# Will this change to a Trainium2 kernel pass its check?

The kernel runs 3 model parts in a row (vith, minicpm2, bitnet) on the 8 cores of one Trainium2 chip. It is written with Tile and Bass and kept as a source tree under src/, which a build step joins into one file. The check builds it, runs it in the instruction-level simulator with the race detector on, and compares the outputs with a reference. The source before the change passes.

## The change

~~~diff
--- a/src/bitnet/ffn.py
+++ b/src/bitnet/ffn.py
@@ -1,6 +1,7 @@
 from src.common.env import ACT, ALU, BF16, F32, P
 from src.common.mm import accumulate, over
-from src.common.weave import Pause
+from src.common.pipeline import Pipeline
+from src.common.weave import Pause, pe
 from src.bitnet.config import HM, KH, MY_D, MY_HID, TOKENS
 def hidden(env, rings, port, every, rs, weights):
     nc, tile = env.nc, env.arena.tile
@@ -28,9 +29,11 @@
     env.copy(mine[:], pt[:], "dve")
     port.gather(mine[:].rearrange("p k t -> p (k t)"))
 def down(env, ring, hidall, wd, x1):
-    ps = env.arena.bank(ring, [TOKENS, MY_D])
-    yield from accumulate(env, ps[:], over(8 * KH, lambda k: hidall[:, k // KH, (k % KH) * TOKENS : (k % KH + 1) * TOKENS], lambda k: wd[:, k, :]), MY_D)
     y = env.arena.tile("b_y2", [TOKENS, MY_D])
-    env.nc.vector.tensor_tensor(y[:], ps[:], x1[:], ALU.add)
+    with Pipeline(env, "b_down", [hidall, wd], [x1, y]) as line:
+        ps = line.bank(ring, [TOKENS, MY_D])
+        line.fill(ps, [(hidall[:, k // KH, (k % KH) * TOKENS : (k % KH + 1) * TOKENS], wd[:, k, :]) for k in range(8 * KH)])
+        line.empty(env.nc.vector, env.nc.vector.tensor_tensor, y[:], ps[:], x1[:], ALU.add)
+    yield pe(MY_D, 8 * KH)
     return y
 
--- a/src/bitnet/oproj.py
+++ b/src/bitnet/oproj.py
@@ -1,16 +1,19 @@
 from src.common.env import ALU, AXIS, BF16, F32, P
 from src.common.exchange import Move
-from src.common.mm import accumulate, over
 from src.common.norms import inv_sqrt, square_sum
+from src.common.pipeline import Pipeline
+from src.common.weave import pe
 from src.bitnet.config import D, MY_D, QH, TOKENS
 SEND = 3 * 96 + 2
 def project(env, rings, port, mixall, wo, x, gain):
     nc, tile = env.nc, env.arena.tile
     mix = mixall[:].rearrange("p r (b h) -> p (r b) h", h=QH)
-    ps = env.arena.bank(rings["mm"], [TOKENS, MY_D])
-    yield from accumulate(env, ps[:], over(QH, lambda h: mix[:, :, h], lambda h: wo[:, h, :]), MY_D)
     x1, xb = tile("b_x1", [TOKENS, MY_D], F32), tile("b_xb", [TOKENS, 384])
-    nc.vector.tensor_tensor(x1[:], ps[:], x[:], ALU.add)
+    with Pipeline(env, "b_o", [mixall, wo], [x, x1]) as line:
+        ps = line.bank(rings["mm"], [TOKENS, MY_D])
+        line.fill(ps, [(mix[:, :, h], wo[:, h, :]) for h in range(QH)])
+        line.empty(nc.vector, nc.vector.tensor_tensor, x1[:], ps[:], x[:], ALU.add)
+    yield pe(MY_D, QH)
     nc.vector.tensor_copy(xb[:, 0:MY_D], x1[:])
     nc.vector.tensor_copy(xb[:, MY_D:384], x1[:, 256:320])
     ss = env.arena.small()
--- a/src/bitnet/qkv.py
+++ b/src/bitnet/qkv.py
@@ -1,20 +1,22 @@
 from src.common.env import P
 from src.common.exchange import Landing, Move
-from src.common.mm import accumulate, over
+from src.common.pipeline import Pipeline
+from src.common.weave import pe
 from src.bitnet.config import KD, MY_B
 def landings():
     return [Landing(f"b_{name}g", [MY_B, 8, n]) for name, n in (("q", 320), ("k", 80), ("v", 80))]
 def project(env, ring, port, hT, w):
-    nc, tile = env.nc, env.arena.tile
-    ps = env.arena.bank(ring, [96, 480])
+    nc = env.nc
+    part = env.arena.tile("b_qkvp", [96, 480])
     rows = hT[:].rearrange("p r (o k) -> p (r o) k", k=KD)
-    yield from accumulate(env, ps[:], over(KD, lambda k: rows[:, 0:96, k], lambda k: w[:, k, :]), 480)
-    part = tile("b_qkvp", [96, 480])
-    nc.vector.tensor_copy(part[:, 0:320], ps[:, 0:320])
-    nc.scalar.copy(part[:, 320:480], ps[:, 320:480])
+    with Pipeline(env, "b_qkv", [hT, w], [part]) as line:
+        ps = line.bank(ring, [96, 480])
+        line.fill(ps, [(rows[:, 0:96, k], w[:, k, :]) for k in range(KD)])
+        line.empty(nc.vector, nc.vector.tensor_copy, part[:], ps[:])
     moves, c0 = [], 0
     for got, n in zip(port.tiles, (320, 80, 80)):
         moves.append(Move(got[:], part[:, c0 : c0 + n], rearrange="R (S i) f -> S i R f"))
         c0 += n
     port.send(moves)
+    yield pe(480, KD)
 
--- a/src/common/pipeline.py
+++ b/src/common/pipeline.py
@@ -2,7 +2,7 @@
     def __init__(self, env, name, reads, others):
         self.env, self.name, self.reads, self.others = env, name, reads, others
         self.filled, self.emptied = env.semaphores
-        self.banks, self.done = [], {}
+        self.banks, self.done, self.steps = [], {}, 0
     def __enter__(self):
         self.section = self.env.tc.tile_critical(name=self.name, done=self.done)
         self.section.__enter__()
@@ -14,12 +14,12 @@
         for k, (lhsT, rhs) in enumerate(pairs):
             last = self.env.nc.tensor.matmul(ps[:], lhsT=lhsT, rhs=rhs, start=k == 0, stop=k == len(pairs) - 1)
         last.then_inc(self.filled, 1)
-    def empty(self, op, out, ps, *rest, **named):
-        self.env.nc.scalar.wait_ge(self.filled, len(self.banks))
-        op(out, ps, *rest, **named).then_inc(self.emptied, 1)
+    def empty(self, engine, op, *operands, **named):
+        engine.wait_ge(self.filled, len(self.banks))
+        op(*operands, **named).then_inc(self.emptied, 1)
+        self.steps += 1
     def __exit__(self, *error):
-        n = len(self.banks)
-        self.done[(self.filled, n)] = [t[:] for t in self.reads]
-        self.done[(self.emptied, n)] = [t[:] for t in (*self.banks, *self.others)]
+        self.done[(self.filled, len(self.banks))] = [t[:] for t in self.reads]
+        self.done[(self.emptied, self.steps)] = [t[:] for t in (*self.banks, *self.others)]
         return self.section.__exit__(*error)
 
--- a/src/vith/qkv.py
+++ b/src/vith/qkv.py
@@ -12,11 +12,11 @@
             for w, b, dst, scale in ((wk, cols["bk"], kT, 1.0), (wq, cols["bq_s"], qT, SCALE)):
                 ps = line.bank("xy.mm", [DH, group.width])
                 line.fill(ps, [(w[:, k, h * DH : (h + 1) * DH], hT[:, k, :]) for k in range(KD)])
-                line.empty(nc.scalar.activation, dst[:, h, group.tokens], ps[:], ACT.Identity, bias=b[0:DH, h : h + 1], scale=scale)
+                line.empty(nc.scalar, nc.scalar.activation, dst[:, h, group.tokens], ps[:], ACT.Identity, bias=b[0:DH, h : h + 1], scale=scale)
 def project_v(env, group, hT, wv, out):
     with Pipeline(env, f"v{group.name}", [hT, wv], [out[2]]) as line:
         for j, m in enumerate(group.chunks):
             ps = line.bank("xy.mm", [P, MY_HEADS * DH])
             line.fill(ps, [(hT[:, k, j * P : (j + 1) * P], wv[:, k, :]) for k in range(KD)])
-            line.empty(env.nc.scalar.activation, out[2][:, m, :], ps[:], ACT.Copy)
+            line.empty(env.nc.scalar, env.nc.scalar.activation, out[2][:, m, :], ps[:], ACT.Copy)
 
~~~

## Review

The change moves three bitnet matmuls from accumulate into Pipeline sections and lets Pipeline.empty name its engine. The first question is how src/common/pipeline.py sets its semaphores, banks, done map and the entry into tile_critical before the change.

~~~text
$ cat -n src/common/pipeline.py | sed -n '1,40p'
1	class Pipeline:
2	    def __init__(self, env, name, reads, others):
3	        self.env, self.name, self.reads, self.others = env, name, reads, others
4	        self.filled, self.emptied = env.semaphores
5	        self.banks, self.done = [], {}
6	    def __enter__(self):
7	        self.section = self.env.tc.tile_critical(name=self.name, done=self.done)
8	        self.section.__enter__()
9	        return self
10	    def bank(self, ring, shape):
11	        self.banks.append(self.env.arena.bank(ring, shape))
12	        return self.banks[-1]
13	    def fill(self, ps, pairs):
14	        for k, (lhsT, rhs) in enumerate(pairs):
15	            last = self.env.nc.tensor.matmul(ps[:], lhsT=lhsT, rhs=rhs, start=k == 0, stop=k == len(pairs) - 1)
16	        last.then_inc(self.filled, 1)
17	    def empty(self, op, out, ps, *rest, **named):
18	        self.env.nc.scalar.wait_ge(self.filled, len(self.banks))
19	        op(out, ps, *rest, **named).then_inc(self.emptied, 1)
20	    def __exit__(self, *error):
21	        n = len(self.banks)
22	        self.done[(self.filled, n)] = [t[:] for t in self.reads]
23	        self.done[(self.emptied, n)] = [t[:] for t in (*self.banks, *self.others)]
24	        return self.section.__exit__(*error)
~~~

The lines show one pair, self.filled and self.emptied, taken from env.semaphores, with waits at the count of banks so far and done entries on both. The question is where that pair is allocated, and which other code uses Pipeline, tile_critical or the semaphores.

~~~text
$ grep -rnE 'semaphore|tile_critical|Pipeline|wait_ge|then_inc|sem_clear|oproj|ffn\.|qkv\.|project\(|down\(|b_qkvp|b_x1|b_y2' src
src/minicpm2/chain.py:4:from src.minicpm2 import attn, entry, ffn, oproj, qkv
src/minicpm2/chain.py:14:    yield from qkv.project(env, source, rings, port.tile, s.tiles["m_wqkv"], s.rope, s.mqkv)
src/minicpm2/chain.py:24:    yield from project(env, "m_o", g, rings["mm"], [got], lambda j, c: mixT[:, j, c * 128 : (c + 1) * 128], lambda j, n0, n1: wo[:, j, n0:n1], 2, D, rank=1)
src/minicpm2/chain.py:28:    x1 = yield from ranked(oproj.sum_and_norm(env, g, rings, ah, got.tiles, s.mx[int(g.name)], s.cols["m"]["g_m"]), rank)
src/minicpm2/chain.py:31:    hid = yield from ffn.hidden(env, g, rings["mm"], ah.tile, t["m_wgate"], t["m_wup"])
src/minicpm2/chain.py:34:    yield from project(env, "m_d", g, rings["mm"], gots, lambda j, c: hid[:, j, c * 128 : (c + 1) * 128], lambda j, n0, n1: wd[:, j, n0:n1], KH, D, rank=lambda: 1 if "b_hid" in env.events else 2)
src/minicpm2/chain.py:38:        s.y1[part.name] = yield from ffn.finish(env, part, rings["mm"], tiles, x1)
src/minicpm2/qkv.py:7:def project(env, source, rings, hT, w, rope, out):
src/schedule.py:89:    yield need("b_x1")
src/tables.py:13:        s.mqkv = m_qkv.homes(env)
src/common/partials.py:4:def project(env, name, group, ring, ports, side, w, kn, width, block=512, rank=2):
src/common/stream.py:19:        self.sems = [env.tc.alloc_semaphore(f"stream{i}") for i in range(RING)]
src/common/stream.py:34:            with env.tc.tile_critical(name=f"load_{name}", done={(sem, 16 * len(moves)): [tile[:]]}):
src/common/stream.py:36:                    env.nc.sync.dma_start(out=dst, in_=src).then_inc(sem, 16)
src/common/env.py:18:        self.semaphores = [tc.alloc_semaphore(n) for n in ("filled", "emptied")]
src/common/pipeline.py:1:class Pipeline:
src/common/pipeline.py:4:        self.filled, self.emptied = env.semaphores
src/common/pipeline.py:7:        self.section = self.env.tc.tile_critical(name=self.name, done=self.done)
src/common/pipeline.py:16:        last.then_inc(self.filled, 1)
src/common/pipeline.py:18:        self.env.nc.scalar.wait_ge(self.filled, len(self.banks))
src/common/pipeline.py:19:        op(out, ps, *rest, **named).then_inc(self.emptied, 1)
src/vith/chain.py:5:from src.vith import attn, ffn, ln_in, oproj, qkv
src/vith/chain.py:10:    out, hTs, hs = qkv.homes(env), [env.arena.tile("v_hT", [128, KD, g.width], slots=2) for g in GROUPS], []
src/vith/chain.py:21:    qkv.project_qk(env, GROUPS[0], hTs[0], t["v_wq"], t["v_wk"], cols, out)
src/vith/chain.py:23:    qkv.project_v(env, GROUPS[0], hTs[0], t["v_wv"], out)
src/vith/chain.py:25:    qkv.project_qk(env, GROUPS[1], hTs[1], t["v_wq"], t["v_wk"], cols, out)
src/vith/chain.py:26:    qkv.project_v(env, GROUPS[1], hTs[1], t["v_wv"], out)
src/vith/chain.py:39:        s.base = oproj.residual(env, t["v_xown"], t["v_rows"][:, 0, :])
src/vith/chain.py:40:    yield from project(env, "v_o", g, rings["mm"], [got], lambda h, c: mixT[:, h, c * 128 : (c + 1) * 128], lambda h, n0, n1: wo[:, h, n0:n1], MY_HEADS, D, rank=1)
src/vith/chain.py:45:    base2 = yield from oproj.sum_and_norm(env, g, rings, ah, got.tiles, s.base, t["v_rows"][:, 1, :], cols)
src/vith/chain.py:49:    hid = yield from ffn.up(env, g, rings["mm"], ah.tile, t["v_wup"], cols["bup"])
src/vith/chain.py:52:    yield from project(env, "v_d", g, rings["mm"], [got], lambda j, c: hid[:, j, c * 128 : (c + 1) * 128], lambda j, n0, n1: wd[:, j, n0:n1], KH, D)
src/vith/chain.py:55:    s.y0[g.name] = yield from ffn.finish(env, g, rings["mm"], got.tiles, base2)
src/vith/qkv.py:2:from src.common.pipeline import Pipeline
src/vith/qkv.py:10:    with Pipeline(env, f"qk{group.name}", [hT, wq, wk], [qT, kT, cols["tile"], cols["bq_tile"]]) as line:
src/vith/qkv.py:17:    with Pipeline(env, f"v{group.name}", [hT, wv], [out[2]]) as line:
src/bitnet/chain.py:3:from src.bitnet import attn, entry, ffn, oproj, qkv
src/bitnet/chain.py:10:    new = open_("b_new", qkv.landings())
src/bitnet/chain.py:12:    yield from qkv.project(env, rings["mm"], new, ah.tile, t["b_wqkv"])
src/bitnet/chain.py:24:    every = open_("b_x1", [Landing("b_every", [128, 8, oproj.SEND], view=lambda ap: ap.bitcast(oproj.F32))])
(50 lines in all)
~~~

src/common/env.py line 18 allocates one filled and one emptied semaphore, and src/vith/qkv.py lines 10 and 17 are existing users of the pair beside stream.py's own semaphores. The question is where the library defines tile_critical.

~~~text
$ grep -rnE 'tile_critical|critical|alloc_semaphore' lib/concourse
(library or docs, not printed)
~~~

The hits place the declaration of tile_critical at lib/concourse/tile_rust.pyi line 849, with wait_critical_data_deps at 847. The question is what its text says of done counts.

~~~text
$ cat -n lib/concourse/tile_rust.pyi | sed -n '845,924p'
(library or docs, not printed)
~~~

The stub's signature gives tile_critical a done map from a semaphore and count to access patterns. The question is which page and lines in docs/ describe critical sections and their done argument.

~~~text
$ grep -rnE 'done=|done map|tile_critical' docs
(library or docs, not printed)
~~~

The section on critical sections is pointed to in docs/trainium-docs/programming-models/02-tile.md at lines 118 to 160, with values counted from the section's entry. The question is what order two sections sharing a semaphore need, and which accesses may be listed under which key.

~~~text
$ cat -n docs/trainium-docs/programming-models/02-tile.md | sed -n '114,172p'
(library or docs, not printed)
~~~

Those lines show that, for a semaphore listed in done, Tile adds the entry count to the body's own wait_ge and holds an increment made by this core until the earlier section's count is complete, that whole tiles are to be listed and that a listed TileQueue slot is refused. The question is what tiles src/bitnet/chain.py hands to the three sections, and in what order with sends.

~~~text
$ cat -n src/bitnet/chain.py | sed -n '1,60p'
1	from src.common.exchange import Landing
2	from src.common.weave import need, wait
3	from src.bitnet import attn, entry, ffn, oproj, qkv
4	from src.bitnet.config import HM, KD, KH, MY_B, QH
5	def chain(env, s, rings):
6	    t, cols, open_ = s.tiles, s.cols["b"], env.ports.open
7	    ah = open_("b_in", [Landing("b_hT", [128, 8, KD * 16])])
8	    yield from entry.norm_gather(env, rings, ah, s.y1["0"], cols["g_a"])
9	    yield wait(5.0)
10	    new = open_("b_new", qkv.landings())
11	    yield need("b_wqkv")
12	    yield from qkv.project(env, rings["mm"], new, ah.tile, t["b_wqkv"])
13	    yield wait(2.5)
14	    yield need("b_kT")
15	    env.done("b_turn")
16	    pr, raw = yield from attn.turn(env, rings, new.tiles, s.rot, s.kT)
17	    mixT = yield from attn.attend(env, rings, s.qblk, s.kT, t["b_v"], pr, raw)
18	    mix = open_("b_mix", [Landing("b_mixall", [128, 8, QH * MY_B])])
19	    mix.gather(mixT[:].rearrange("p b h -> p (b h)"))
20	    yield need("rows10")
21	    x2 = entry.residual(env, s.rows10)
22	    env.done("b_attn")
23	    yield wait(8.0)
24	    every = open_("b_x1", [Landing("b_every", [128, 8, oproj.SEND], view=lambda ap: ap.bitcast(oproj.F32))])
25	    yield need("b_wo")
26	    x1 = yield from oproj.project(env, rings, every, mix.tile, t["b_wo"], x2, cols["g_m"])
27	    env.done("b_x1")
28	    yield wait(6.0)
29	    hid = open_("b_hid", [Landing("b_hidall", [HM, 8, KH * 96])])
30	    yield need("b_wup")
31	    yield from ffn.hidden(env, rings, hid, every.tile, oproj.scale(env, every.tile), (t["b_wgate"], t["b_wup"]))
32	    env.done("b_hid")
33	    yield wait(5.5)
34	    out = open_("y2", [Landing("y2_all", [96, 8, 320])])
35	    yield need("b_wd")
36	    y2 = yield from ffn.down(env, rings["mm"], hid.tile, t["b_wd"], x1)
37	    out.gather(y2[:])
38	    yield wait(5.0)
39	    env.nc.sync.dma_start(out=env.outs[2][:, :], in_=out.tile[:].rearrange("t r n -> t (r n)"))
~~~

The lines show ah.tile, mix.tile and hid.tile passed with b_wqkv, b_wo and b_wd, x2 coming from entry.residual, and stages interleaved by need and wait. The question is how src/common/exchange.py places those landing tiles.

~~~text
$ cat -n src/common/exchange.py | sed -n '1,80p'
1	from contextlib import ExitStack
2	from dataclasses import dataclass, field
3	from src.common.env import BF16, RANKS
4	from src.common.rehearsal import Ghost
5	GROUP = [list(range(RANKS))]
6	EARLY = 2
7	SETTLE = 14.0
8	@dataclass
9	class Landing:
10	    name: str
11	    shape: list
12	    dtype: object = BF16
13	    zero: bool = False
14	    dram: bool = False
15	    view: object = None
16	    def make(self, env):
17	        if self.dram:
18	            return env.nc.dram_tensor(self.name, self.shape, self.dtype, addr_space="Shared")
19	        tile = env.arena.tile(self.name, self.shape, self.dtype)
20	        if self.zero:
21	            env.nc.vector.memset(tile[:], 0.0)
22	        return tile
23	    def written(self, tile):
24	        whole = tile[tuple(slice(None) for _ in self.shape)]
25	        return self.view(whole) if self.view else whole
26	@dataclass
27	class Move:
28	    out: object
29	    src: object
30	    repeat: str = None
31	    rearrange: str = None
32	    sizes: dict = None
33	@dataclass
34	class Port:
35	    key: str
36	    landings: list
37	    ports: object = None
38	    tiles: list = field(default_factory=list)
39	    sem: object = None
40	    cc: object = None
41	    @property
42	    def tile(self):
43	        return self.tiles[0]
44	    def send(self, moves):
45	        self.ports.send(self, moves)
46	    def gather(self, src):
47	        out = self.landings[0].written(self.tile)
48	        self.send([Move(out, src, repeat="R p f -> S p R f")])
49	class Ports:
50	    def __init__(self, env, sizes, rehearsal=None):
51	        self.env, self.sizes, self.rehearsal = env, sizes, rehearsal
52	        self.known, self.sent, self.section, self.stack = {}, 0, -1, ExitStack()
53	        if rehearsal is None:
54	            self.order = env.arena.sends
55	            self.enter()
56	    def open(self, key, landings):
57	        if self.rehearsal:
58	            port = self.known[key] = Port(key, landings, self)
59	            port.first = self.rehearsal.now
60	            port.tiles = [l.make(self.env) for l in landings]
61	            port.notes = self.rehearsal.tiles[-sum(not l.dram for l in landings) :] if any(not l.dram for l in landings) else []
62	            self.rehearsal.landings[key] = landings
63	            return port
64	        return self.known.setdefault(key, Port(key, landings, self))
65	    def enter(self):
66	        self.section += 1
67	        start = sum(self.sizes[: self.section])
68	        keys = self.order[start : start + self.sizes[self.section]] if self.section < len(self.sizes) else []
69	        if not keys:
70	            return
71	        outs = []
72	        for key in keys:
73	            port = self.known.setdefault(key, Port(key, self.env.arena.landings[key], self))
74	            port.tiles = [l.make(self.env) for l in port.landings]
75	            outs += [l.written(t) for l, t in zip(port.landings, port.tiles)]
76	        cc = self.stack.enter_context(self.env.tc.collective(replica_groups=GROUP, shared_outs=outs, sems=len(keys), stream=f"s{self.section % 2}"))
77	        for key, sem in zip(keys, cc.sems):
78	            self.known[key].sem, self.known[key].cc = sem, cc
79	    def send(self, port, moves):
80	        self.sent += 1
~~~

The landing tiles come from env.arena.tile, are made when a collective opens, and follow an order taken from a rehearsal. Hazards now named: shared bytes or banks from that rehearsal, counts on filled and emptied, and arrival order into landings. The question is how src/common/rehearsal.py derives lifetimes.

~~~text
$ cat -n src/common/rehearsal.py | sed -n '1,80p'
1	class Ghost:
2	    def __init__(self, touch=None, shape=None):
3	        self._touch, self.shape = touch, shape
4	    def _next(self, *args, **named):
5	        for one in (self, *args, *named.values()):
6	            if isinstance(one, Ghost) and one._touch:
7	                one._touch()
8	        return Ghost(self._touch, self.shape)
9	    def __getattr__(self, name):
10	        if name.startswith("__"):
11	            raise AttributeError(name)
12	        return Ghost(self._touch, self.shape)
13	    __call__ = __getitem__ = __add__ = __radd__ = _next
14	    def __enter__(self):
15	        return self
16	    def __exit__(self, *_):
17	        return False
18	    def __iter__(self):
19	        return iter((self,))
20	class Rehearsal:
21	    def __init__(self):
22	        self.time, self.position, self.tiles, self.turns = 0.0, 0, [], {}
23	        self.sends, self.landings, self.events, self.idle = [], {}, {}, []
24	    @property
25	    def now(self):
26	        return self.time, self.position
27	    def tile(self, name, shape, dtype, slots):
28	        self.position += 1
29	        self.turns[name] = turn = self.turns.get(name, -1) + 1
30	        note = {"name": name, "slot": turn % slots, "slots": slots, "shape": list(shape), "dtype": dtype, "first": self.now, "last": self.now}
31	        self.tiles.append(note)
32	        def touch(longer=0.0):
33	            self.position += 1
34	            note["last"] = max(note["last"], (self.time + longer, self.position))
35	        return Ghost(touch, list(shape))
~~~

The rehearsal keeps for each tile a first and last moment of time and position; touching an operand Ghost moves last. The question is which lines in src/common turn those moments into addresses or pools, define bank, and define pe and accumulate.

~~~text
$ grep -rnE 'alloc_sbuf|alloc_psum|tile_pool|pool\(|\"last\"\]|\"first\"\]|longer|def (bank|tile|small|pe|accumulate|over|wait|need|release|place|close|done|copy)\b|class Arena|addr|TileQueue|at_|LIFE|Pause\(' src/common
src/common/mm.py:2:def accumulate(env, ps, pairs, columns, rank=2):
src/common/mm.py:11:def over(count, lhsT, rhs):
src/common/arena.py:17:        old = items.get(key, (0, n["first"], n["last"]))
src/common/arena.py:18:        items[key] = (max(size, old[0]), min(n["first"], old[1]), max(n["last"], old[2]))
src/common/arena.py:20:def place(notes, tries=400):
src/common/arena.py:51:class Arena:
src/common/arena.py:58:    def tile(self, name, shape, dtype=BF16, slots=1):
src/common/arena.py:63:    def small(self, width=1, dtype=F32):
src/common/arena.py:65:    def bank(self, ring, shape, dtype=F32):
src/common/weave.py:12:def pe(columns, count=1, bulk=0, vec=0.0):
src/common/weave.py:13:    return Pause(cost=max(columns * COLUMN, FLOOR) * count, bulk=bulk, vec=vec)
src/common/weave.py:14:def wait(us, rank=0):
src/common/weave.py:15:    return Pause(wait=us, bulk=rank)
src/common/weave.py:23:def need(event):
src/common/weave.py:24:    return Pause(need=event)
src/common/rehearsal.py:27:    def tile(self, name, shape, dtype, slots):
src/common/rehearsal.py:32:        def touch(longer=0.0):
src/common/rehearsal.py:34:            note["last"] = max(note["last"], (self.time + longer, self.position))
src/common/env.py:27:    def copy(self, out, in_, engine=None):
src/common/env.py:43:    def done(self, event, at=0.0):
src/common/exchange.py:18:            return env.nc.dram_tensor(self.name, self.shape, self.dtype, addr_space="Shared")
src/common/exchange.py:42:    def tile(self):
src/common/exchange.py:101:                note["first"] = min(note["first"], entry)
src/common/attend.py:31:        yield Pause(cost=cost, vec=0.4 + 0.33 * n, heavy=i < len(units) + 1, bulk=rank)
src/common/pipeline.py:10:    def bank(self, ring, shape):
~~~

src/common/arena.py merges first and last per item in lines 17 and 18 and defines place at line 20, with Arena from line 51 and bank at line 65; pe returns a Pause with cost, bulk and vec. The question is how tiles with nearby lifetimes share bytes, whether by alloc_sbuf_tensor_at with distinct names, and how a bank is named.

~~~text
$ cat -n src/common/arena.py | sed -n '1,80p'
1	from random import Random
2	from concourse import mybir
3	from src.common.env import BF16, F32
4	from src.common.rehearsal import Ghost
5	CAPACITY = 212800
6	ALIGN = 32
7	BANK = 2048
8	def size_of(note):
9	    n = mybir.dt.size(note["dtype"])
10	    for d in note["shape"][1:]:
11	        n *= d
12	    return -(-n // ALIGN) * ALIGN
13	def items_of(notes):
14	    items = {}
15	    for n in notes:
16	        key, size = (n["name"], n["slot"]), size_of(n)
17	        old = items.get(key, (0, n["first"], n["last"]))
18	        items[key] = (max(size, old[0]), min(n["first"], old[1]), max(n["last"], old[2]))
19	    return [(k, *v) for k, v in items.items()]
20	def place(notes, tries=400):
21	    items = items_of(notes)
22	    span = max(i[3] for i in items)[0]
23	    best = None
24	    for n in range(tries):
25	        rng = Random(n)
26	        life, noise = (n % 8) / 4, 0.0 if n < 8 else 0.6
27	        weight = lambda i: i[1] * (1 + life * (i[3][0] - i[2][0]) / span) * (1 + noise * rng.random())
28	        offsets, failed = place_in_order(sorted(items, key=lambda i: (-weight(i), i[0])))
29	        if not failed:
30	            return offsets
31	        best = failed if best is None or failed[1] < best[1] else best
32	    key, size, first, last = best
33	    raise AssertionError(f"arena: no room for {key} ({size} bytes, {first}..{last}): {crowd(items, first, last)}")
34	def place_in_order(items):
35	    done, offsets = [], {}
36	    for key, size, first, last in items:
37	        at = 0
38	        for start, end, f, l in sorted(done):
39	            if f <= last and first <= l and start < at + size and at < end:
40	                at = end
41	        if at + size > CAPACITY:
42	            return None, (key, size, first, last)
43	        done.append((at, at + size, first, last))
44	        offsets[key] = at
45	    return offsets, None
46	def crowd(items, first, last):
47	    moments = sorted({i[2] for i in items if first <= i[2] <= last} | {first})
48	    total, when = max((sum(i[1] for i in items if i[2] <= t <= i[3]), t) for t in moments)
49	    alive = sorted(((i[1], i[0][0]) for i in items if i[2] <= when <= i[3]), reverse=True)
50	    return f"{total} bytes at {when}: {alive[:24]}"
51	class Arena:
52	    def __init__(self, rings, rehearsal, sbuf=None, psum=None, sends=()):
53	        self.rings, self.sbuf, self.psum = rings, sbuf, psum
54	        self.rehearsal = None if sbuf else rehearsal
55	        self.offsets = place(rehearsal.tiles) if sbuf else None
56	        self.sends, self.landings = sends, rehearsal.landings
57	        self.turns = {}
58	    def tile(self, name, shape, dtype=BF16, slots=1):
59	        if self.rehearsal:
60	            return self.rehearsal.tile(name, shape, dtype, slots)
61	        turn = self.turns[name] = self.turns.get(name, -1) + 1
62	        return self.sbuf.tile(shape, dtype, name=name, tag=f"{name}_{turn}", offset=self.offsets[name, turn % slots])
63	    def small(self, width=1, dtype=F32):
64	        return self.tile("small", [128, width], dtype, slots=48)
65	    def bank(self, ring, shape, dtype=F32):
66	        if self.rehearsal:
67	            return Ghost(None, list(shape))
68	        turn = self.turns[ring] = self.turns.get(ring, -1) + 1
69	        bank = self.rings[ring][turn % len(self.rings[ring])]
70	        return self.psum.tile(shape, dtype, name=f"ps_{ring}", tag=f"ps_{ring}_{turn}", offset=bank * BANK)
~~~

SBUF tiles and banks are pool tiles at fixed offsets, and place shares bytes when the first-to-last intervals do not meet. Open still: arrival into ah.tile, mix.tile and hid.tile before the body's matmuls, and the earlier send after b_qkv. The question is how lines 79 on of exchange.py send, wait for arrival and set the landing lifetimes.

~~~text
$ cat -n src/common/exchange.py | sed -n '79,130p'
79	    def send(self, port, moves):
80	        self.sent += 1
81	        if self.rehearsal:
82	            self.rehearsal.sends.append((port.key, self.rehearsal.now, port.notes))
83	            for m in moves:
84	                m.out(m.src)
85	                m.src._touch(SETTLE)
86	            return
87	        assert self.order[self.sent - 1] == port.key, (self.order[self.sent - 1], port.key)
88	        total = 0
89	        for m in moves:
90	            total += port.cc.remote_dma_broadcast_einops(m.out, m.src, remote_sem=port.sem, repeat=m.repeat, rearrange=m.rearrange, sizes=m.sizes)
91	        port.cc.wait_inc(port.sem, total, acquire=[l.written(t) for l, t in zip(port.landings, port.tiles)])
92	        if self.sent == sum(self.sizes[: self.section + 1]) - EARLY:
93	            self.stack.close()
94	            self.enter()
95	def plan_sections(rehearsal, sizes):
96	    assert sum(sizes) == len(rehearsal.sends), f"{len(rehearsal.sends)} sends: {[k for k, _, _ in rehearsal.sends]}"
97	    start, entry = 0, (0.0, 0)
98	    for n in sizes:
99	        for _, _, notes in rehearsal.sends[start : start + n]:
100	            for note in notes:
101	                note["first"] = min(note["first"], entry)
102	        start += n
103	        entry = rehearsal.sends[start - 1 - EARLY][1]
104	    return [k for k, _, _ in rehearsal.sends]
105	def partial(out, src):
106	    return Move(out, src, rearrange="R (S i) f -> S (R i) f")
107	def rows_in_dram(out, src):
108	    return Move(out, src, repeat="R (c i) f -> S c R i f", sizes={"i": 16})
~~~

Lines 84 to 91 of exchange.py show that a send touches its source for SETTLE longer and that wait_inc acquires the landing views in traced order ahead of any later reader. The placement and send order after the changed pauses were not computed. The question is whether the changed kernel passes the check.

## Verdict

1. The change puts three bitnet matmul groups into Pipeline sections, drained by nc.vector, with one pe pause after each. Tile ordered these accesses itself before; now the wait on filled orders the drain behind the matmuls inside the body, and emptied is listed in done for later work.
2. Counts: each new section has one bank, one fill and one empty, so both semaphores gain 1, as done lists. env.py line 18 shares the pair with vith. By 02-tile.md, for a semaphore listed in done, Tile adds the entry count to the body's own wait_ge and holds an increment made by this core until the earlier section's count is complete, so a DVE increment cannot be taken for an ACT one. Closed.
3. Lost waits: the PSUM read follows wait_ge on filled, raised by the last matmul. Inputs are listed under filled; bank, output and residual under emptied. The diff's bodies access no other tensor. Closed.
4. Arrival: exchange.py line 91 acquires the landing views before the section is traced, and by 02-tile.md, with done= Tile holds an instruction of the body back until what came before on its tensors is over. Closed.
5. Shared bytes: arena.py lines 36 to 44 separate meeting lifetimes. Ghost operands are still touched in the body, and exchange.py line 85 extends b_qkvp by SETTLE. Closed for a placement that succeeds.
6. Blocked order: the bank is taken and emptied without a pause between, and the waits point back in traced order. A cycle is unlikely, though accumulate and the scheduler's order were not read.
7. The risk that weighs most is the changed pauses altering send order or room in place. Line 87 checks the rehearsed order, but the new placement was not computed. It stays open and likely fits.

Forecast: passes.

## The check

~~~text
tile_stack_vith_minicpm2_bitnet.py: 47 modules, 1614 lines
Relative error of output 0 in the simulator: 3.750e-03
Relative error of output 1 in the simulator: 4.215e-03
Relative error of output 2 in the simulator: 7.184e-03
1 passed
~~~

## What the pass rests on

The changed kernel passed with output 2 at 7.184e-03, so the answer held, while the pass does not show which order carries it. The question is whether the three bitnet drains on DVE fail once the wait on filled stands on nc.scalar, as before the change, and which section is named.

In Pipeline.empty the wait on filled stands on the engine that drains the bank. Tile adds no waits between instructions of a body, so this wait alone orders the DVE read of ps behind the last matmul in b_qkv, b_o and b_down. With the wait put back on nc.scalar, vith keeps its order because it drains on ACT, but DVE may read the bank early. The first failure is likely in b_qkv, with tensor_copy reading bytes that an earlier tensor of the ring left there.

~~~diff
--- a/src/common/pipeline.py
+++ b/src/common/pipeline.py
@@ -15,7 +15,7 @@
             last = self.env.nc.tensor.matmul(ps[:], lhsT=lhsT, rhs=rhs, start=k == 0, stop=k == len(pairs) - 1)
         last.then_inc(self.filled, 1)
     def empty(self, engine, op, *operands, **named):
-        engine.wait_ge(self.filled, len(self.banks))
+        self.env.nc.scalar.wait_ge(self.filled, len(self.banks))
         op(*operands, **named).then_inc(self.emptied, 1)
         self.steps += 1
     def __exit__(self, *error):
~~~

The build likely passes and the simulator stops at the DVE tensor_copy of b_qkv with a bad read of PSUM, potentially conflicting or uninitialized; a RaceCondition between that read and the matmul is the next likeliest result.

~~~text
tile_stack_vith_minicpm2_bitnet.py: 47 modules, 1614 lines
E   concourse.bass_interp.WorkerFailure: Worker process crashed during simulation: 1 (exit code 1), 2 (exit code 1), 3 (exit code 1), 4 (exit code 1), 5 (exit code 1), 6 (exit code 1), 7 (exit code 1), 8 (exit code 1)
E   Worker 1 raised RuntimeError: Attempt to read data for psum tensor ps_x.mm_2075 (id: 193) accessed memory that's potentially conflicting with
E     - ps_x.mm_1805 (debug: Some(OpDebugInfo(OpDebugInfoData { op_name: None, tensorizer_id: None, filename: Some("tile_stack_vith_minicpm2_bitnet.py"), lineno: Some(158), bass_funcname: Some("common_arena__Arena.bank"), kernel_name: Some("test_tile_stack_vith_minicpm2_bitnet:timed_kernel"), 
E     - ps_x.mm_1917 (debug: Some(OpDebugInfo(OpDebugInfoData { op_name: None, tensorizer_id: None, filename: Some("tile_stack_vith_minicpm2_bitnet.py"), lineno: Some(158), bass_funcname: Some("common_arena__Arena.bank"), kernel_name: Some("test_tile_stack_vith_minicpm2_bitnet:timed_kernel"), 
E    [len(self.mem_ids) = 239]
E   caused by RuntimeError: in instruction I-2097: OpDebugInfo(OpDebugInfoData { op_name: None, tensorizer_id: None, filename: Some("tile_stack_vith_minicpm2_bitnet.py"), lineno: Some(909), bass_funcname: Some("common_pipeline__Pipeline.empty"), kernel_name: Some("test_tile_stack_vith_minicpm2_bitnet:timed_kernel"), 
E   (The other workers' errors are in this exception's `raised`, and on stderr.)
1 failed
~~~

## Why

In src/common/pipeline.py, Pipeline.empty puts the wait on filled, which the last matmul of fill raises, on the engine that drains the bank: nc.vector in b_qkv, b_o and b_down, nc.scalar in vith. By 02-tile.md, Tile puts no waits of its own between the instructions of a tile_critical body. The changed kernel passed. With that one wait moved to nc.scalar, the run failed: in Pipeline.empty, worker 1's read of ps_x.mm_2075 met memory potentially conflicting with ps_x.mm_1805 and ps_x.mm_1917. The message names no section, but vith's Pipeline banks come from xy.mm. The runs do not isolate the done entries or the sharing of the semaphores with vith.

In these runs, Pipeline drains held where the wait on filled stood on the draining engine, and a drain failed where nc.scalar waited while nc.vector drained.

Read before the verdict: src/common/pipeline.py:1-40, lib/concourse/tile_rust.pyi:845-924, docs/trainium-docs/programming-models/02-tile.md:114-172, src/bitnet/chain.py:1-60, src/common/exchange.py:1-80, src/common/rehearsal.py:1-80, src/common/arena.py:1-80, src/common/exchange.py:79-130.
